# Will this change to a Trainium2 kernel pass its check?

The kernel runs 3 model parts in a row (internvit, dcn, santa) on the 8 cores of one Trainium2 chip. It is written with Tile and Bass and kept as a source tree under src/, which a build step joins into one file. The check builds it, runs it in the instruction-level simulator with the race detector on, and compares the outputs with a reference. The source before the change passes.

## The change

~~~diff
--- a/src/internvit/feed.py
+++ b/src/internvit/feed.py
@@ -4,16 +4,15 @@
 class Up:
     def __init__(self, k, f, m, half):
         self.k, self.f, self.m, self.done, self.out = k, f, m, {}, {}
-        self.h = getattr(m, "h" + half)
+        self.h = [m.hA[:].unsqueeze(1), m.hA1[:].unsqueeze(1)] if half == "A" else [m.hB[:]]
         self.banks = [k.arena.pp[g // 2][:, g % 2, :].rearrange("p (m q) -> p m q", m=4) for g in range(4)]
-    def part(self, g, side=None):
-        k, f = self.k, self.f
+    def part(self, g, i=0):
+        k, f, h, n = self.k, self.f, self.h[i], 128 // len(self.h)
         w = [k.stream.view(f"up{g // 2 * 2 + i}") for i in range(2)]
-        bank, h = self.banks[g].rearrange("p m (s q) -> p m s q", s=2), self.h
-        sides = slice(0, 2) if side is None else slice(side, side + 1)
-        for i in range(4):
-            c = (g % 2 * 4 + i) * P
-            ins = accumulate(k, bank[:, i, sides, :], ((w[j // 4][:, j % 4, c : c + P], h[:, sides, j, :]) for j in range(cfg.KB)))
+        for b in range(4):
+            c = (g % 2 * 4 + b) * P
+            out = self.banks[g][:, b, n * i : n * i + n]
+            ins = accumulate(k, out, ((w[j // 4][:, j % 4, c : c + P], h[:, :, j, :]) for j in range(cfg.KB)))
         self.done[g] = f.pe.tick(ins)
     def gelu(self, g):
         f, nc = self.f, self.k.nc
--- a/src/internvit/mlp.py
+++ b/src/internvit/mlp.py
@@ -16,28 +16,29 @@
         for g in range(4):
             up.part(g, 1)
             up.gelu(g)
-            if g == 1:
+            if g == 2:
                 o = b.project(pp[3][:, 0, :].rearrange("p (k q) -> p k q", k=8))
                 f.finish(o, v.gotB, k.stream.slot("wo0"), k.stream.slot("wo1"))
                 b.residual()
                 f.sp.wait(o, b.x2m)
                 beside(f)
-            if g == 2:
-                b.mean()
-                b.center()
         nc.scalar.preload_act_table_set(LOG_EXP)
+        down(k, f, m, pp[2], up.out, range(2))
+        b.mean()
+        b.center()
+        down(k, f, m, pp[2], up.out, range(2, 5))
         b.variance()
         b.finish()
         b.carry()
         fold(f)
         nc.scalar.preload_act_table_set(GELU)
-        f.finish(up.done[3], m.hA, *(k.stream.slot(f"up{j}") for j in range(4)))
+        f.finish(up.done[3], m.hA, m.hA1, *(k.stream.slot(f"up{j}") for j in range(4)))
         f.finish(b.rsm, pp[3], k.c.eps6)
         f.finish(b.sqm, m.xhB)
         f.finish(b.varied, m.xhB, m.sqB, m.rsB, k.c.ones)
         f.finish(b.carried, m.rsB, m.cB, m.x2B, v.xb, m.db)
         f.finish(up.out[3], pp[0], pp[1])
-        done = down(k, f, m, pp[2], up.out)
+        done = down(k, f, m, pp[2], up.out, range(5, 16))
         share_a(k, f, m, pp[2], done, b.carried)
         f.finish(done, m.hid, *(k.stream.slot(f"down{j}") for j in range(4)))
 def second_up(k, m):
--- a/src/internvit/norm2.py
+++ b/src/internvit/norm2.py
@@ -9,6 +9,7 @@
         self.got = getattr(v, "got" + name)
         for n in ("x2", "c", "xh", "sq", "rs", "h", "s"):
             setattr(self, "t" + n if n in "hs" else n, getattr(m, n + name))
+        self.own = self.th[:] if name == "A" else self.th[:, 0]
     def wide(self, name):
         return wide(self.k.late.block(cfg.N + name, cfg.KB), cfg.OWN)
     def project(self, bank, blocks=range(cfg.KB)):
@@ -45,7 +46,7 @@
         f.dve.wait(self.rsm, self.cg)
         t = f.dve.tick(nc.vector.tensor_mul(self.c[:], self.c[:], self.rs[:].unsqueeze(1).broadcast_to([P, cfg.KB, cfg.OWN])))
         f.dve.wait(t)
-        self.h = f.dve.tick(nc.vector.tensor_add(self.th[:, 0], self.c[:], self.wide("b_m")))
+        self.h = f.dve.tick(nc.vector.tensor_add(self.own, self.c[:], self.wide("b_m")))
         f.finish(self.h, self.th)
     def carry(self):
         f, nc = self.f, self.k.nc
--- a/src/internvit/plan.py
+++ b/src/internvit/plan.py
@@ -39,7 +39,8 @@
     "beat": ([1], F32, 76128),
 }
 MLP = {
-    "hA": ([2, 8, 64], BF16, 79872),
+    "hA": ([8, 64], BF16, 79872),
+    "hA1": ([8, 64], BF16, 80896),
     "xhA": ([8, 64], BF16, 49152),
     "xhB": ([8, 64], BF16, 82944),
     "sqA": ([8, 64], BF16, 50176),
--- a/src/schedule.py
+++ b/src/schedule.py
@@ -29,7 +29,7 @@
     enter.to_owners(line, v.mixa, v.gotA)
     line.settle()
     half_b.run(k, v, m, att)
-    line.to_sibling(m.hA[:, 1], m.hA[:, 0])
+    line.to_sibling(m.hA1[:], m.hA[:])
     enter.to_owners(line, v.mixb, v.gotB)
     line.settle()
     vmlp.first(k, v, m, lambda f: weights.fold(k, f), lambda f: small_loads(k, f, d, s))
--- a/src/setup.py
+++ b/src/setup.py
@@ -30,5 +30,5 @@
     return v, m, d, s
 def arrivals(v, m, d, s):
     parts = [getattr(p, n) for n in ("yT", "x1all", "d2got", "stall", "h2all") for p in d.parts]
-    return [v.srall, v.gotA, v.gotB, *(getattr(m, n + h) for n in "hg" for h in "AB"), *parts, s.st3all, s.yall, *s.every0.values(), *s.every1.values(), s.got0, s.got1, *s.every2a, *s.every2b]
+    return [v.srall, v.gotA, v.gotB, m.hA1, m.hB, m.gA, m.gB, *parts, s.st3all, s.yall, *s.every0.values(), *s.every1.values(), s.got0, s.got1, *s.every2a, *s.every2b]
 
~~~

## Review

The change splits hA into hA and hA1, moves residual, mean and center of half B later, and interleaves down parts with them. The diff shows parts of src/internvit/mlp.py only. How is the whole of that file laid out?

~~~text
$ cat -n src/internvit/mlp.py | sed -n '1,80p'
1	from src.dcn.parts import COLUMNS as PARTS
2	from src.internvit import config as cfg
3	from src.internvit.feed import Up, down
4	from src.internvit.norm2 import Half
5	from src.common.types import ACT, ALU, GELU, LOG_EXP, wide
6	def first(k, v, m, fold, beside):
7	    nc, pp = k.nc, k.arena.pp
8	    k.pid = nc.vector.partition_id()
9	    with k.flows.section("vit_mlp_a") as f:
10	        k.stream.behind_sends(f, "sd0")
11	        nc.scalar.preload_act_table_set(GELU)
12	        b = Half(k, f, v, m, "B", pp[3][:, 1, 0:128], f.dve)
13	        up = Up(k, f, m, "A")
14	        for g in range(4):
15	            up.part(g, 0)
16	        for g in range(4):
17	            up.part(g, 1)
18	            up.gelu(g)
19	            if g == 1:
20	                o = b.project(pp[3][:, 0, :].rearrange("p (k q) -> p k q", k=8))
21	                f.finish(o, v.gotB, k.stream.slot("wo0"), k.stream.slot("wo1"))
22	                b.residual()
23	                f.sp.wait(o, b.x2m)
24	                beside(f)
25	            if g == 2:
26	                b.mean()
27	                b.center()
28	        nc.scalar.preload_act_table_set(LOG_EXP)
29	        b.variance()
30	        b.finish()
31	        b.carry()
32	        fold(f)
33	        nc.scalar.preload_act_table_set(GELU)
34	        f.finish(up.done[3], m.hA, *(k.stream.slot(f"up{j}") for j in range(4)))
35	        f.finish(b.rsm, pp[3], k.c.eps6)
36	        f.finish(b.sqm, m.xhB)
37	        f.finish(b.varied, m.xhB, m.sqB, m.rsB, k.c.ones)
38	        f.finish(b.carried, m.rsB, m.cB, m.x2B, v.xb, m.db)
39	        f.finish(up.out[3], pp[0], pp[1])
40	        done = down(k, f, m, pp[2], up.out)
41	        share_a(k, f, m, pp[2], done, b.carried)
42	        f.finish(done, m.hid, *(k.stream.slot(f"down{j}") for j in range(4)))
43	def second_up(k, m):
44	    pp = k.arena.pp
45	    with k.flows.section("vit_up_b") as f:
46	        up = Up(k, f, m, "B")
47	        for g in range(4):
48	            up.part(g)
49	            up.gelu(g)
50	        f.finish(down(k, f, m, pp[3], up.out, range(3)), pp[3], k.stream.slot("down0"))
51	        f.finish(up.done[3], m.hB, *(k.stream.slot(f"up{j}") for j in range(4)))
52	        f.finish(up.out[3], m.hid, k.late.cols, pp[0], pp[1])
53	def share_a(k, f, m, pair, done, carried):
54	    nc = k.nc
55	    out = pair[:].rearrange("p b (m q) -> p (b m) q", m=4)
56	    ls = wide(k.late.block(cfg.N + "ls_m", cfg.KB), cfg.OWN)
57	    c, x2, s = m.cA, m.x2A, m.sA
58	    f.dve.wait(done, carried)
59	    sent = f.dve.tick(nc.vector.tensor_mul(s[:], out[:, :, 64:128], ls))
60	    f.finish(sent, s)
61	    t = f.dve.tick(nc.vector.tensor_mul(c[:], out[:, :, 0:64], ls))
62	    f.dve.wait(t)
63	    o = f.dve.tick(nc.vector.tensor_add(c[:], c[:], x2[:]))
64	    f.finish(o, c, x2, pair, k.late.cols)
65	    return sent
66	def share_b(k, f, m, pair, done):
67	    nc, dve, act = k.nc, [], []
68	    f.dve.wait(done)
69	    f.act.wait(done)
70	    for bank in (0, 1):
71	        mine, his = slice(4 * bank, 4 * bank + 4), range(4 - 4 * bank, 8 - 4 * bank)
72	        out = [pair[:, i, :].rearrange("p (m q) -> p m q", m=4) for i in (bank, 1 - bank)]
73	        f.dve.wait(*act)
74	        ls = wide(k.late.block(cfg.N + "ls_m", cfg.KB)[:, mine], cfg.OWN)
75	        dve.append(f.dve.tick(nc.vector.tensor_mul(m.cB[:, mine, :], out[0][:, :, 0:64], ls)))
76	        f.act.wait(*dve[:bank])
77	        for i, j in enumerate(his):
78	            ins = nc.scalar.activation(m.sB[:, j, :], out[1][:, i, 64:128], ACT.Identity, scale=k.late.col(cfg.N + "ls_m", j))
79	        act.append(f.act.tick(ins))
80	    f.finish(dve[1], m.cB, pair, k.late.cols)
~~~

The diff shows parts of src/internvit/feed.py only. What does the rest of the file hold, in particular down, gelu and the waits on the pieces of up?

~~~text
$ cat -n src/internvit/feed.py | sed -n '1,80p'
1	from src.internvit import config as cfg
2	from src.common.pe import accumulate
3	from src.common.types import ACT, P
4	class Up:
5	    def __init__(self, k, f, m, half):
6	        self.k, self.f, self.m, self.done, self.out = k, f, m, {}, {}
7	        self.h = getattr(m, "h" + half)
8	        self.banks = [k.arena.pp[g // 2][:, g % 2, :].rearrange("p (m q) -> p m q", m=4) for g in range(4)]
9	    def part(self, g, side=None):
10	        k, f = self.k, self.f
11	        w = [k.stream.view(f"up{g // 2 * 2 + i}") for i in range(2)]
12	        bank, h = self.banks[g].rearrange("p m (s q) -> p m s q", s=2), self.h
13	        sides = slice(0, 2) if side is None else slice(side, side + 1)
14	        for i in range(4):
15	            c = (g % 2 * 4 + i) * P
16	            ins = accumulate(k, bank[:, i, sides, :], ((w[j // 4][:, j % 4, c : c + P], h[:, sides, j, :]) for j in range(cfg.KB)))
17	        self.done[g] = f.pe.tick(ins)
18	    def gelu(self, g):
19	        f, nc = self.f, self.k.nc
20	        f.act.wait(self.done[g])
21	        for i in range(4):
22	            ins = nc.scalar.activation(self.m.hid[:, 4 * g + i, :], self.banks[g][:, i, :], ACT.Gelu_apprx_tanh, bias=self.k.late.col(cfg.N + "b_up", 4 * g + i))
23	        self.out[g] = f.act.tick(ins)
24	def down(k, f, m, pair, hid, blocks=range(16)):
25	    nc = k.nc
26	    out = pair[:].rearrange("p b (m q) -> p (b m) q", m=4)
27	    for j in blocks:
28	        w = k.stream.view(f"down{j // 4}")
29	        if hid:
30	            f.pe.wait(hid[j // 4])
31	        for i in range(8):
32	            ins = nc.tensor.matmul(out[:, i, :], w[:, j % 4, i * P : (i + 1) * P], m.hid[:, j, :], start=j == 0 and i % 4 == 0, stop=j == 15, skip_group_check=True)
33	    return f.pe.tick(ins)
~~~

The down range argument exists already. Hazards to weigh: the arrival guard for hA1, PE order around mean, and PSUM pp[2] start bits. The earlier lines left open what Half does in mean, center, variance and finish. Which engines and tiles do its methods in src/internvit/norm2.py use, and which waits does each hold?

~~~text
$ cat -n src/internvit/norm2.py | sed -n '1,80p'
1	from src.internvit import config as cfg
2	from src.common.norm import center, column_sums, inverse_root
3	from src.common.pe import accumulate
4	from src.common.types import ALU, P, wide
5	class Half:
6	    def __init__(self, k, f, v, m, name, stats, helper):
7	        self.k, self.f, self.v, self.m, self.stats, self.helper = k, f, v, m, stats, helper
8	        self.s = slice(0, 64) if name == "A" else slice(64, 128)
9	        self.got = getattr(v, "got" + name)
10	        for n in ("x2", "c", "xh", "sq", "rs", "h", "s"):
11	            setattr(self, "t" + n if n in "hs" else n, getattr(m, n + name))
12	    def wide(self, name):
13	        return wide(self.k.late.block(cfg.N + name, cfg.KB), cfg.OWN)
14	    def project(self, bank, blocks=range(cfg.KB)):
15	        f, k = self.f, self.k
16	        w = [k.stream.view("wo0"), k.stream.view("wo1")]
17	        for i, m in enumerate(blocks):
18	            ins = accumulate(k, bank[:, i, :], ((w[j // 4][:, j % 4, m * P : (m + 1) * P], self.got[:, j, :]) for j in range(cfg.KB)))
19	        self.projected, self.bank = f.pe.tick(ins), bank
20	        return self.projected
21	    def residual(self, blocks=range(cfg.KB)):
22	        f, nc, v = self.f, self.k.nc, self.v
23	        f.dve.wait(self.projected)
24	        for i, m in enumerate(blocks):
25	            ins = nc.vector.scalar_tensor_tensor(self.x2[:, m, :], self.bank[:, i, :], self.k.late.col(cfg.N + "ls_a", m), v.xb[:, m, self.s], ALU.mult, ALU.add)
26	        self.x2m = f.dve.tick(ins)
27	        self.helper.wait(self.x2m)
28	        copy = nc.scalar.copy if self.helper is f.act else self.helper.eng.tensor_copy
29	        b = slice(blocks[0], blocks[-1] + 1)
30	        self.xhm = self.helper.tick(copy(self.xh[:, b, :], self.x2[:, b, :]))
31	    def mean(self):
32	        self.summed = column_sums(self.k, self.f, self.stats[:, 0:64], self.xh, self.xhm)
33	    def center(self):
34	        f, nc = self.f, self.k.nc
35	        self.cm, self.sqm = center(self.k, f, self.c, self.x2, self.stats[:, 0:64], cfg.D, self.sq, self.helper, self.summed, self.x2m)
36	        f.dve.wait(self.sqm)
37	        self.cg = f.dve.tick(nc.vector.tensor_mul(self.c[:], self.c[:], self.wide("g_m")))
38	    def variance(self, beside=None):
39	        self.varied = column_sums(self.k, self.f, self.stats[:, 64:128], self.sq, self.sqm)
40	        if beside:
41	            beside()
42	        self.rsm = inverse_root(self.k, self.f, self.rs[:], self.stats[:, 64:128], self.k.c.eps6, self.varied, 1.0 / cfg.D)
43	    def finish(self):
44	        f, nc = self.f, self.k.nc
45	        f.dve.wait(self.rsm, self.cg)
46	        t = f.dve.tick(nc.vector.tensor_mul(self.c[:], self.c[:], self.rs[:].unsqueeze(1).broadcast_to([P, cfg.KB, cfg.OWN])))
47	        f.dve.wait(t)
48	        self.h = f.dve.tick(nc.vector.tensor_add(self.th[:, 0], self.c[:], self.wide("b_m")))
49	        f.finish(self.h, self.th)
50	    def carry(self):
51	        f, nc = self.f, self.k.nc
52	        f.dve.wait(self.cm, self.xhm)
53	        self.carried = f.dve.tick(nc.vector.tensor_add(self.x2[:], self.x2[:], wide(self.m.db[:], cfg.OWN)))
~~~

The arrivals list is still unresolved. Where does src define finish, section, and the line object with to_sibling and settle?

~~~text
$ grep -rnE 'def (view|slot|behind_sends|to_sibling|settle|accumulate|finish|wait|tick|section|to_owners|fold)\b|^class ' src
src/internvit/norm2.py:5:class Half:
src/internvit/norm2.py:43:    def finish(self):
src/internvit/feed.py:4:class Up:
src/internvit/enter.py:4:def to_owners(line, mix, got):
src/internvit/attend.py:6:class Attend:
src/internvit/qkv.py:22:class Project:
src/internvit/ln1.py:92:class Turn:
src/dcn/parts.py:4:class Part:
src/dcn/cross0.py:11:class First:
src/dcn/weights.py:3:def fold(k, f):
src/dcn/cross1.py:9:class Second:
src/common/params.py:2:class Pack:
src/common/arena.py:13:class Arena:
src/common/flow.py:4:class Lane:
src/common/flow.py:7:    def tick(self, ins):
src/common/flow.py:11:    def wait(self, *marks):
src/common/flow.py:16:class Flow:
src/common/flow.py:25:    def finish(self, mark, *tensors):
src/common/flow.py:31:class Flows:
src/common/flow.py:39:    def section(self, name):
src/common/stream.py:1:class Stream:
src/common/stream.py:11:    def slot(self, key):
src/common/stream.py:13:    def view(self, key, part=0):
src/common/stream.py:28:    def behind_sends(self, flow, upto):
src/common/exchange.py:6:class Group:
src/common/exchange.py:9:class Line:
src/common/exchange.py:19:    def settle(self, group=None):
src/common/exchange.py:42:    def to_sibling(self, out, mine):
src/common/exchange.py:64:class Exchange:
src/common/pe.py:2:def accumulate(k, out, terms, **flags):
src/common/kernel.py:6:class Kernel:
src/santa/up.py:16:class Norm:
src/build.py:43:class Module:
~~~

Norm2 finishes its own h tile. The diff drops hA from the arrivals list. What does to_sibling order in src/common/exchange.py?

~~~text
$ cat -n src/common/exchange.py | sed -n '1,80p'
1	from collections import Counter
2	from contextlib import contextmanager
3	from concourse import mybir
4	from concourse.replica_groups import get_cc_xor_peer_info, get_hbm_peer
5	from src.common.types import CORES, GROUPS
6	class Group:
7	    def __init__(self, sem):
8	        self.sem, self.broadcasts, self.single, self.sources = sem, 0, Counter(), []
9	class Line:
10	    def __init__(self, tc, cc):
11	        self.tc, self.cc, self.used = tc, cc, 0
12	        self.keep_count()
13	    def _sem(self):
14	        self.used += 1
15	        return self.cc.sems[self.used - 1]
16	    def keep_count(self):
17	        before, self.sent = getattr(self, "sent", None), Group(self._sem())
18	        return before
19	    def settle(self, group=None):
20	        g = group or self.sent
21	        if g.single:
22	            for arm in self.tc.SwitchCoreId([mybir.EngineType.Pool], n=128):
23	                self.cc.wait_inc(g.sem, g.broadcasts + g.single[arm.logical], acquire_for_writing=g.sources, block_collective=True)
24	        else:
25	            self.cc.wait_inc(g.sem, g.broadcasts, acquire_for_writing=g.sources, block_collective=True)
26	        g.broadcasts, g.single, g.sources = 0, Counter(), []
27	    def _broadcast(self, items, kind):
28	        sem, g, total = self._sem(), self.sent, 0
29	        for out, mine, pattern in items:
30	            g.broadcasts += self.tc.nc.gpsimd.remote_dma_broadcast_local_sem_inc
31	            g.sources.append(mine[:])
32	            total += self.cc.remote_dma_broadcast_einops(out[:], mine[:], remote_sem=sem, local_sem=g.sem, **{kind: pattern})
33	        self.cc.wait_inc(sem, total, acquire=[out[:] for out, _, _ in items])
34	    def _single(self, arm, to, out, mine, sem):
35	        g = self.sent
36	        g.single[arm] += bin(to["dma_engine_mask"]).count("1")
37	        self.cc.remote_dma(out, mine, remote_sem=sem, local_sem=g.sem, **to)
38	    def gather(self, *items):
39	        self._broadcast(items, "repeat")
40	    def swap(self, *items):
41	        self._broadcast(items, "rearrange")
42	    def to_sibling(self, out, mine):
43	        sem = self._sem()
44	        self.sent.sources.append(mine)
45	        for arm in self.tc.SwitchCoreId([mybir.EngineType.Pool], n=128):
46	            peer = get_hbm_peer(arm.pa)
47	            to = dict(pid=peer.peer_pid, routing_id=peer.peer_routing_id, dma_engine_mask=peer.peer_dma_mask)
48	            self._single(arm.logical, to, out, mine, sem)
49	        self.cc.wait_inc(sem, 16, acquire=[out])
50	    def to_first(self, *items):
51	        sem = self._sem()
52	        self.sent.sources += [mine for _, mine, _ in items]
53	        route = lambda core, rank, node: get_cc_xor_peer_info(core, rank, node_id_4=node)
54	        total = sum(bin(route(r, r, 0).peer_dma_mask).count("1") for r in range(1, CORES))
55	        for arm in self.tc.SwitchCoreId([mybir.EngineType.Pool], n=128):
56	            rank = arm.logical % CORES
57	            if rank:
58	                peer = route(arm.logical, rank, arm.node_id_4)
59	                to = dict(pid=peer.peer_pid, routing_id=peer.peer_routing_id, dma_engine_mask=peer.peer_dma_mask)
60	                for slot, mine, _ in items:
61	                    self._single(arm.logical, to, slot(rank), mine, sem)
62	            else:
63	                self.cc.wait_inc(sem, total * len(items), acquire=[every[:] for _, _, every in items])
64	class Exchange:
65	    def __init__(self, k):
66	        self.k = k
67	    @contextmanager
68	    def line(self, n, outs):
69	        with self.k.tc.collective(replica_groups=GROUPS, sems=n, shared_outs=outs) as cc:
70	            yield Line(self.k.tc, cc)
~~~

Grep pointed to src/common/flow.py for tick, wait, finish and section. How does a flow release tiles?

~~~text
$ cat -n src/common/flow.py | sed -n '1,80p'
1	from contextlib import contextmanager
2	ENGINES = ("pe", "act", "dve", "pool", "sp")
3	SETS = 3
4	class Lane:
5	    def __init__(self, eng, sem, section):
6	        self.eng, self.sem, self.section, self.n, self.seen = eng, sem, section, 0, {}
7	    def tick(self, ins):
8	        ins.then_inc(self.sem, 1)
9	        self.n += 1
10	        return (self.sem, self.n, self.section)
11	    def wait(self, *marks):
12	        for mark in marks:
13	            if mark is not None and mark[2] == self.section and self.seen.get(id(mark[0]), 0) < mark[1]:
14	                self.seen[id(mark[0])] = mark[1]
15	                self.eng.wait_ge(mark[0], mark[1])
16	class Flow:
17	    def __init__(self, done, lanes, section):
18	        self.done, self.lanes, self.section, self.loads = done, lanes, section, {}
19	        for name, lane in lanes.items():
20	            setattr(self, name, lane)
21	    def load(self, lane, sem, out, in_):
22	        lane.eng.dma_start(out=out, in_=in_).then_inc(sem, 16)
23	        self.loads[sem] = self.loads.get(sem, 0) + 16
24	        return (sem, self.loads[sem], self.section)
25	    def finish(self, mark, *tensors):
26	        self.done.setdefault(mark[:2], []).extend(t[:] for t in tensors)
27	    def end(self, *tensors, lanes=ENGINES):
28	        for name in lanes:
29	            if self.lanes[name].n:
30	                self.finish((self.lanes[name].sem, self.lanes[name].n), *tensors)
31	class Flows:
32	    def __init__(self, tc):
33	        nc = tc.nc
34	        self.tc, self.count = tc, 0
35	        self.engines = dict(pe=nc.tensor, act=nc.scalar, dve=nc.vector, pool=nc.gpsimd, sp=nc.sync)
36	        shared = dict(pool=tc.alloc_semaphore("pool"), sp=None)
37	        self.sems = [shared | {e: tc.alloc_semaphore(f"{e}{i}") for e in ENGINES[:3]} for i in range(SETS)]
38	    @contextmanager
39	    def section(self, name):
40	        sems = self.sems[self.count % SETS]
41	        self.count += 1
42	        done = {}
43	        flow = Flow(done, {e: Lane(self.engines[e], sems[e], self.count) for e in ENGINES}, self.count)
44	        with self.tc.tile_critical(name=name, done=done):
45	            yield flow
46	            for lane in flow.lanes.values():
47	                if lane.n:
48	                    done.setdefault((lane.sem, lane.n), [])
49	            for sem, n in flow.loads.items():
50	                done.setdefault((sem, n), [])
~~~

Norm2 calls center, column_sums and inverse_root. Which engines and waits do these hold in src/common/norm.py?

~~~text
$ cat -n src/common/norm.py | sed -n '1,60p'
1	from src.common.pe import accumulate
2	from src.common.types import ACT, ALU, P
3	def statistics(k, f, st, x, n, *ready):
4	    f.dve.wait(*ready)
5	    width = x.shape[1] // n
6	    for i in range(n):
7	        ins = k.nc.vector.bn_stats(st[:, i, :], x[:, i * width : (i + 1) * width])
8	    return f.dve.tick(ins)
9	def aggregate(k, f, mv, parts):
10	    for out, part in zip(mv, parts, strict=True):
11	        ins = k.nc.vector.bn_aggr(out, part)
12	    return f.dve.tick(ins)
13	def inverse_root(k, f, rs, var, eps, ready, scale=1.0):
14	    nc = k.nc
15	    f.act.wait(ready)
16	    m = f.act.tick(nc.scalar.activation(rs, var, ACT.Ln, bias=eps[:], scale=scale))
17	    f.act.wait(m)
18	    return f.act.tick(nc.scalar.activation(rs, rs, ACT.Exp, scale=-0.5))
19	def column_sums(k, f, out, x, ready):
20	    f.pe.wait(ready)
21	    return f.pe.tick(accumulate(k, out, ((k.c.ones[:], x[:, j, :]) for j in range(x.shape[1]))))
22	def center(k, f, c, x, sums, width, sq, helper, *ready):
23	    nc, n = k.nc, x.shape[1]
24	    f.dve.wait(*ready)
25	    bc = sums.unsqueeze(1).broadcast_to([P, n, sums.shape[1]])
26	    cm = f.dve.tick(nc.vector.scalar_tensor_tensor(c[:], bc, -1.0 / width, x[:], ALU.mult, ALU.add))
27	    helper.wait(cm)
28	    if helper is f.act:
29	        return cm, f.act.tick(nc.scalar.activation(sq[:], c[:], ACT.Square))
30	    return cm, helper.tick(helper.eng.tensor_tensor(sq[:], c[:], c[:], ALU.mult))
~~~

Who calls Up, part or Half elsewhere, and who uses pp[2]?

~~~text
$ grep -rnE 'Up\(|\.part\(|Half\(|k\.sems\.|stream\.(issue|ready|behind_sends)|pp\[2\]' src
src/internvit/mlp.py:10:        k.stream.behind_sends(f, "sd0")
src/internvit/mlp.py:12:        b = Half(k, f, v, m, "B", pp[3][:, 1, 0:128], f.dve)
src/internvit/mlp.py:13:        up = Up(k, f, m, "A")
src/internvit/mlp.py:15:            up.part(g, 0)
src/internvit/mlp.py:17:            up.part(g, 1)
src/internvit/mlp.py:40:        done = down(k, f, m, pp[2], up.out)
src/internvit/mlp.py:41:        share_a(k, f, m, pp[2], done, b.carried)
src/internvit/mlp.py:46:        up = Up(k, f, m, "B")
src/internvit/mlp.py:48:            up.part(g)
src/internvit/half_b.py:19:        k.stream.behind_sends(f, "d23")
src/internvit/half_b.py:21:        a = Half(k, f, v, m, "A", pp[0][:, 1, 0:128], f.dve)
src/internvit/half_b.py:33:        f.finish(att.exps[att.blocks - 1], pp[2])
src/internvit/enter.py:9:        k.stream.issue(f, "c0")
src/internvit/enter.py:11:        vbank = [pp[2][:, i, :].rearrange("p (b c) -> p b c", b=4) for i in range(2)]
src/internvit/enter.py:25:        proj.inverses([pp[2][:, i, :] for i in range(2)], pp[0][:, 0, :])
src/internvit/enter.py:53:        f.finish(att.exps[att.blocks - 1], pp[2])
src/internvit/qkv.py:6:    return k.arena.pp[2][0:ROWS, 1, 0:384]
src/internvit/qkv.py:14:    f.finish(m, v.wraw, v.bsel, v.brow, c.pos, k.arena.pp[2])
src/internvit/ln1.py:12:        v.loaded.append(f.load(f.sp, k.sems.x[i], v.xs[i][:], x[256 * i : 256 * i + 256, :].rearrange("(p t) c -> p t c", t=2)))
src/internvit/ln1.py:16:    xl = f.load(f.act, k.sems.own[0], v.xl[:], x[bass.ds(k.apid * P, P), :])
src/internvit/ln1.py:20:        f.load(f.act, k.sems.early, v.gb[:, i, :], ins[cfg.N + n].rearrange("(p j) -> p j", p=P))
src/internvit/ln1.py:22:        e = f.load(f.act, k.sems.early, v.brow[0:1, b, :], ins[cfg.N + "b_" + n].rearrange("(o c) -> o c", o=1))
src/internvit/ln1.py:25:    weights = [f.load(f.sp, k.sems.w[b], v.wraw[:, b], ins[cfg.N + "w_" + n].rearrange("(p j) c -> p j c", p=P)) for b, n in enumerate("qkv")]
src/internvit/ln1.py:30:    f.finish(k.late.load(f, f.sp, k.sems.late), v.pk1)
src/internvit/ln1.py:36:        k.stream.issue(f, "up0")
src/internvit/ln1.py:40:            own = f.load(f.sp, k.sems.own[1], v.xo[at : at + n, :], rows[bass.ds(k.spid * n, n), :])
src/internvit/ln1.py:71:        out = pp[2][0:ROWS, 0, 0:P]
src/internvit/ln1.py:75:        f.finish(m, v.sr, v.mr, v.t9, v.lnv, v.xl, v.st6, c.eps6, pp[2])
src/schedule.py:17:    att = Attend(k, v, (pp[0], pp[3]), [pp[2][:, i, :] for i in range(2)], [pp[1][:, i, :] for i in range(2)])
src/schedule.py:63:        k.stream.behind_sends(f, "sd3")
src/dcn/cross0.py:14:        self.z = [p.two(k.arena.pp[2][:, j, :]) for j in range(2)]
src/dcn/cross0.py:72:        f.finish(c.crossed, pp[2], d.bc0, d.pk2, d.cols2)
src/dcn/cross0.py:73:        f.finish(c.hidden, pp[2], d.cols2)
src/dcn/finish.py:56:        b = rows(k, f, d, d.parts[1], [pp[2][:, i, :] for i in range(2)], s.every1["B"])
src/dcn/finish.py:58:        f.finish(b, pp[2], k.c.eps5)
src/dcn/weights.py:7:        k.stream.ready(f.dve, key)
src/dcn/weights.py:11:    f.finish(k.tail.load(f, f.sp, k.sems.tail), d.pk2)
src/dcn/weights.py:15:        mark = f.load(f.sp, k.sems.rows, t, row.partition_broadcast(P))
src/dcn/cross1.py:70:            f.finish(o, pp[1], pp[2])
src/santa/mlp.py:12:        norm = Norm(k, f, s, spread(k, f, s, pp[2], b.evacuate), pp[2])
(42 lines in all)
~~~

The lines 15, 17 and 48 of mlp.py are the printed part calls. What do docs say of the start flag and accumulation groups for matmul?

~~~text
$ grep -rnE 'matmul.*(shape|dim|free|size|start)|skip_group_check|(shape|free size).*(moving|rhs)|zero region|accumulation group' docs
(library or docs, not printed)
~~~

Docs lines in 02-psum.md say that a start clears bits, not data, of its bank in the 32-partition quadrants it writes, and that the simulator's group check, for matmuls without skip_group_check=True, allows one open group per bank and quadrant. Section wraps tile_critical and Exchange.line wraps collective. Flow.finish lists tiles under a mark. Which lines in docs explain the entry waits and done marks of a critical section?

~~~text
$ grep -rnE 'tile_critical|done=|boundary|critical section' docs
(library or docs, not printed)
~~~

The grep pointed to 02-tile.md lines 118 to 160. When does an engine wait at a section's tiles with a done table?

~~~text
$ cat -n docs/trainium-docs/programming-models/02-tile.md | sed -n '116,176p'
(library or docs, not printed)
~~~

Docs lines 151 to 154 showed per-instruction entry waits and alias ordering. New out slices have two dimensions while the moving operand has three. Which existing matmul or accumulate operands in src mix ranks?

~~~text
$ grep -rnE 'accumulate\(|tensor\.matmul\(' src
src/internvit/norm2.py:18:            ins = accumulate(k, bank[:, i, :], ((w[j // 4][:, j % 4, m * P : (m + 1) * P], self.got[:, j, :]) for j in range(cfg.KB)))
src/internvit/feed.py:16:            ins = accumulate(k, bank[:, i, sides, :], ((w[j // 4][:, j % 4, c : c + P], h[:, sides, j, :]) for j in range(cfg.KB)))
src/internvit/feed.py:32:            ins = nc.tensor.matmul(out[:, i, :], w[:, j % 4, i * P : (i + 1) * P], m.hid[:, j, :], start=j == 0 and i % 4 == 0, stop=j == 15, skip_group_check=True)
src/internvit/attend.py:20:            ins = nc.tensor.matmul(buf[:, j, :], v.qa[:, h, q : q + P], v.ka[:, h, 512 * j : 512 * j + 512], start=True, stop=True)
src/internvit/attend.py:32:            ins = nc.tensor.matmul(buf[0:72, qb * P : (qb + 1) * P], v.mneg[:, s % 2, qb, :], self.k.c.ident[:], start=True, stop=True)
src/internvit/attend.py:43:        m = f.pe.tick(nc.tensor.matmul(bank, v.ka[:, h, kb * P : (kb + 1) * P], v.qa[:, h, half * cfg.HALF : (half + 1) * cfg.HALF], start=True, stop=True))
src/internvit/attend.py:52:        self.read[n] = f.pe.tick(nc.tensor.matmul(self.mixbanks[s % 2], v.va[:, h, kb, :], v.pT[:, n % RING, :], start=kb == 0, stop=kb == 7))
src/internvit/qkv.py:12:        nc.tensor.matmul(out, v.bsel[:, j, :], v.wraw[:, :, j, :], start=j == 0, stop=False)
src/internvit/qkv.py:13:    m = f.pe.tick(nc.tensor.matmul(out, c.pos[0:1, :], v.brow[0:1, :, :], start=False, stop=False))
src/internvit/qkv.py:32:            ins = nc.tensor.matmul(out, c.neg[:], v.ws[:, :, j, :], start=False, stop=j == cfg.KB - 1)
src/internvit/qkv.py:42:            m = f.pe.tick(nc.tensor.matmul(banks[half], c.invs[:], self.halves[half], start=True, stop=True))
src/internvit/qkv.py:46:            ins = nc.tensor.matmul(columns[:, b : b + 1], self.rows(b // 4, b % 4), c.inv[:], start=True, stop=True)
src/internvit/qkv.py:55:            nc.tensor.matmul(bank, v.ws[:, i, j, :], v.xnT[:, j, s], start=j == 0, stop=False)
src/internvit/qkv.py:60:        m = self.closed[i, half] = f.pe.tick(nc.tensor.matmul(bank, v.lift[:, P * i : P * (i + 1)], self.halves[half], start=False, stop=True))
src/internvit/qkv.py:75:            ins = accumulate(self.k, bank[:, b, :], terms + [(self.rows(half, b), v.lift[:, 2 * P :])])
src/internvit/ln1.py:72:        t = f.pe.tick(nc.tensor.matmul(out, v.t9[:].rearrange("p a b -> p (a b)"), c.ident[:], start=True, stop=True))
src/internvit/ln1.py:105:            ins = nc.tensor.matmul(bank[:, j, :], x[:, j, :], k.c.ident[:], start=True, stop=True)
src/dcn/cross0.py:9:        ins = accumulate(k, bank[:, m, :], ((w[:, j, m * P : (m + 1) * P], rhs(j)) for j in range(n)))
src/dcn/cross0.py:47:            ins = accumulate(k, bank[:, m, :], ((w[:, j, c : c + P], p.h1[:, j, :]) for j in range(2)))
src/dcn/finish.py:17:    z = f.pe.tick(accumulate(k, out, biases + [(p.h2all[:, j, p.block(b)], w3[:, j, :]) for j in range(8)]))
src/dcn/cross1.py:33:        self.shares = f.pe.tick(accumulate(k, self.z2, ((k.c.ident[:], p.d2got[:, r, :]) for r in range(8))))
src/common/norm.py:21:    return f.pe.tick(accumulate(k, out, ((k.c.ones[:], x[:, j, :]) for j in range(x.shape[1]))))
src/common/pe.py:2:def accumulate(k, out, terms, **flags):
src/common/pe.py:5:        ins = k.nc.tensor.matmul(out, lhs, rhs, start=i == 0, stop=i == len(terms) - 1, **flags)
src/common/pe.py:17:        ins = k.nc.tensor.matmul(bank[:, 0:P], k.c.ones[:], k.c.ones[:], start=True, stop=True)
src/santa/down.py:9:        z = f.pe.tick(accumulate(k, bank, ((w[j // 2][:, j % 2, m * P : (m + 1) * P], s.hid[:, j, :]) for j in range(8))))
src/santa/down.py:24:            z = f.pe.tick(accumulate(k, o, ((x, k.c.ident[:]) for x in shares)))
src/santa/up.py:14:            ins = nc.tensor.matmul(bank[:, i, 96 * b : 96 * b + 96], col.broadcast_to([96, P]), c.identf[0:96, 0:96], start=b == 0, stop=b == 1, skip_group_check=True)
src/santa/up.py:32:        return nc.tensor.matmul(banks[m // 2][:, m % 2, 0:192], w[j // 4][:, j % 4, m * P : (m + 1) * P], s.h[:, j, :], start=j == 0 and m % 2 == 0, stop=j == 15, skip_group_check=True)
~~~

The line 12 of qkv.py mixes ranks in the passing kernel. Not shown by any line: an explicit shape rule of matmul and the internals of the collective's list check. The question for the run is whether the changed kernel passes.

## Verdict

1. The change splits hA into hA (79872 to 80896, 8 x 64 x 2 bytes) and hA1 (to 81920), moves half B's projection behind part 2 and its mean behind two down blocks.
2. Arrival: to_sibling acquires hA1, which stands in the arrivals list. The Tile page says that with done= Tile makes a body instruction wait on preceding work that touches its tensors, so part(g, 1) waits. hA stays the send's source for settle, and mlp.py finishes both tiles at up.done[3].
3. PSUM: down opens pp[2]; Up uses pp[0] and pp[1], and the projection and sums use pp[3]. A start clears bits in its own bank only, so pp[2] keeps its sums. Ranges 2, 2 to 5 and 5 to 16 cover 16 blocks once.
4. Waits: down waits for hid[j // 4]. The mean waits for xhm, center for the sums, variance for sqm, and GELU 0 and 1 precede on ACT. There is no cycle.
5. The greatest risk is mixed ranks in matmul; qkv.py line 12 mixes them already. No library rule on ranks was read, so this stays weighed as open but likely harmless.

Forecast: passes.

## The check

~~~text
tile_stack_internvit_dcn_santa.py: 37 modules, 1717 lines
Relative error of output 0 in the simulator: 2.665e-03
Relative error of output 1 in the simulator: 4.486e-03
Relative error of output 2 in the simulator: 5.108e-03
1 passed
~~~

## What the pass rests on

The check passed with relative errors up to 5.108e-03, so the added down calls are ordered in practice. The first of them reads hid, which the ACT engine writes in gelu. Does the race detector in lib judge by order of semaphores or by clock time?

~~~text
$ grep -rnE 'RaceCondition|vector clock|happens.before' lib/concourse
(library or docs, not printed)
~~~

How do lines 9 to 42 of src/internvit/mlp.py read now, and does any PE wait on an ACT mark stand ahead of the first down call?

~~~text
$ cat -n src/internvit/mlp.py | sed -n '6,45p'
6	def first(k, v, m, fold, beside):
7	    nc, pp = k.nc, k.arena.pp
8	    k.pid = nc.vector.partition_id()
9	    with k.flows.section("vit_mlp_a") as f:
10	        k.stream.behind_sends(f, "sd0")
11	        nc.scalar.preload_act_table_set(GELU)
12	        b = Half(k, f, v, m, "B", pp[3][:, 1, 0:128], f.dve)
13	        up = Up(k, f, m, "A")
14	        for g in range(4):
15	            up.part(g, 0)
16	        for g in range(4):
17	            up.part(g, 1)
18	            up.gelu(g)
19	            if g == 2:
20	                o = b.project(pp[3][:, 0, :].rearrange("p (k q) -> p k q", k=8))
21	                f.finish(o, v.gotB, k.stream.slot("wo0"), k.stream.slot("wo1"))
22	                b.residual()
23	                f.sp.wait(o, b.x2m)
24	                beside(f)
25	        nc.scalar.preload_act_table_set(LOG_EXP)
26	        down(k, f, m, pp[2], up.out, range(2))
27	        b.mean()
28	        b.center()
29	        down(k, f, m, pp[2], up.out, range(2, 5))
30	        b.variance()
31	        b.finish()
32	        b.carry()
33	        fold(f)
34	        nc.scalar.preload_act_table_set(GELU)
35	        f.finish(up.done[3], m.hA, m.hA1, *(k.stream.slot(f"up{j}") for j in range(4)))
36	        f.finish(b.rsm, pp[3], k.c.eps6)
37	        f.finish(b.sqm, m.xhB)
38	        f.finish(b.varied, m.xhB, m.sqB, m.rsB, k.c.ones)
39	        f.finish(b.carried, m.rsB, m.cB, m.x2B, v.xb, m.db)
40	        f.finish(up.out[3], pp[0], pp[1])
41	        done = down(k, f, m, pp[2], up.out, range(5, 16))
42	        share_a(k, f, m, pp[2], done, b.carried)
43	        f.finish(done, m.hid, *(k.stream.slot(f"down{j}") for j in range(4)))
44	def second_up(k, m):
45	    pp = k.arena.pp
~~~

The lib lines named RaceCondition without showing how the detector decides. The mlp.py lines show down at line 26 with up.out as its mark source, and a PE wait on an ACT mark ahead of it appears in none of lines 9 to 25. Does the check fail once line 26 passes None instead?

The moved down blocks 0 and 1 at mlp.py line 26 read m.hid on PE, and gelu(0) writes those columns on ACT. Tile does not order the instructions of the section's body against each other, so the wait in feed.py down on hid[j // 4], which is the mark up.out[0], guards this read. With None in place of up.out, blocks 0 and 1 read without it, while block 2 still waits at line 29. The kernel should then fail with a data race on m.hid, even if the GELU has likely finished by then.

~~~diff
--- a/src/internvit/mlp.py
+++ b/src/internvit/mlp.py
@@ -23,7 +23,7 @@
                 f.sp.wait(o, b.x2m)
                 beside(f)
         nc.scalar.preload_act_table_set(LOG_EXP)
-        down(k, f, m, pp[2], up.out, range(2))
+        down(k, f, m, pp[2], None, range(2))
         b.mean()
         b.center()
         down(k, f, m, pp[2], up.out, range(2, 5))
~~~

The likely report is a data race: a RaceCondition between the ACT activation in feed.py gelu that writes m.hid and the PE matmul in feed.py down called from mlp.py line 26.

~~~text
tile_stack_internvit_dcn_santa.py: 37 modules, 1717 lines
E   concourse.bass_interp.WorkerRaceCondition: Worker process crashed during simulation: 3 (exit code 1), 4 (exit code 1), 5 (exit code 1), 6 (exit code 1), 7 (exit code 1), 8 (exit code 1)
E   Worker 3 raised bass_rust.RaceCondition: Single-core race (core 2)
E   READ(timed_kernel/mlp_hid_169) without proper synchronization with prior op WRITE(timed_kernel/mlp_hid_169) which is Activation instruction #84, but this READ is only synchronized with Activation instructions through #83.
E   Prior Instruction I-1757 : ACT Activation wait:S[collective_1_88]>=16 out=[dt.bfloat16@timed_kernel/mlp_hid_169_set:[[2048, 128], [1, 128]]] in=[dt.float32@pp0_set:[[1024, 128], [1, 128]], dt.float32@timed_kernel/vit_cols1_148_set+32:[[64, 128], [1, 1]], 1, 0] func=ActivationFunctionType.Gelu_apprx_tanh  layer=timed_kernel
E   Current Instruction I-1962 :  PE Matmult wait:S[slot_6]>=16 out=[dt.float32@pp2_set:[[1024, 128], [1, 128]]] in=[dt.bfloat16@timed_kernel/mlp_hid_169_set:[[2048, 128], [1, 128]], dt.bfloat16@timed_kernel/ring6_100_set:[[4096, 128], [1, 128]]] start_tensor_calc=True stop_tensor_calc=False tile_size=(128, 128) tile_position=(0, 0)  layer=timed_kernel
E   Prior WRITE AP: PhysicalAccessPattern(ap=[[2048, 128], [1, 128]], offset=0, dtype=dt.bfloat16, dynamic_ap_info=None, memref='timed_kernel/mlp_hid_169', memsetref='timed_kernel/mlp_hid_169_set', shape_register=None, bass_ap=None)
E   Current READ AP: PhysicalAccessPattern(ap=[[2048, 128], [1, 128]], offset=0, dtype=dt.bfloat16, dynamic_ap_info=None, memref='timed_kernel/mlp_hid_169', memsetref='timed_kernel/mlp_hid_169_set', shape_register=None, bass_ap=None)
E   Shadow view of prior WRITE:338
E   Shadow view of current READ:338
E   Prior Instruction Traceback:
E     File "test_sim_stack_internvit_dcn_santa.py", line 1161, in test_tile_stack_internvit_dcn_santa
E       _rtest()
E     File "test_sim_stack_internvit_dcn_santa.py", line 867, in test_tile_stack_internvit_dcn_santa
E       _ret = tile_stack_internvit_dcn_santa_kernel(tc, ins, outs)
E     File "src/main.py:23, in tile_stack_internvit_dcn_santa_kernel
E       schedule__run(k)
E     File "src/schedule.py:21, in schedule__run
E       schedule__internvit(k, line, v, m, d, s, att)
E     File "src/schedule.py:35, in schedule__internvit
E       internvit_mlp__first(k, v, m, lambda f: dcn_weights__fold(k, f), lambda f: schedule__small_loads(k, f, d, s))
E     File "src/internvit/mlp.py:18, in internvit_mlp__first
E       up.gelu(g)
E     File "src/internvit/feed.py:21, in gelu
E       ins = nc.scalar.activation(self.m.hid[:, 4 * g + i, :], self.banks[g][:, i, :], common_types__ACT.Gelu_apprx_tanh, bias=self.k.late.col(internvit_config__N + "b_up", 4 * g + i))
E   Current Instruction Traceback:
E     File "test_sim_stack_internvit_dcn_santa.py", line 1161, in test_tile_stack_internvit_dcn_santa
E       _rtest()
E     File "test_sim_stack_internvit_dcn_santa.py", line 867, in test_tile_stack_internvit_dcn_santa
E       _ret = tile_stack_internvit_dcn_santa_kernel(tc, ins, outs)
E     File "src/main.py:23, in tile_stack_internvit_dcn_santa_kernel
E       schedule__run(k)
E     File "src/schedule.py:21, in schedule__run
E       schedule__internvit(k, line, v, m, d, s, att)
E     File "src/schedule.py:35, in schedule__internvit
E       internvit_mlp__first(k, v, m, lambda f: dcn_weights__fold(k, f), lambda f: schedule__small_loads(k, f, d, s))
E     File "src/internvit/mlp.py:26, in internvit_mlp__first
E       internvit_feed__down(k, f, m, pp[2], None, range(2))
E     File "src/internvit/feed.py:31, in internvit_feed__down
E       ins = nc.tensor.matmul(out[:, i, :], w[:, j % 4, i * common_types__P : (i + 1) * common_types__P], m.hid[:, j, :], start=j == 0 and i % 4 == 0, stop=j == 15, skip_group_check=True)
E   caused by RuntimeError: in instruction I-1962: OpDebugInfo(OpDebugInfoData { op_name: None, tensorizer_id: None, filename: Some("tile_stack_internvit_dcn_santa.py"), lineno: Some(738), bass_funcname: Some("internvit_feed__down"), kernel_name: Some("test_tile_stack_internvit_dcn_santa:timed_kernel"), 
E   (The other workers' errors are in this exception's `raised`, and on stderr.)
1 failed
~~~

## Why

The down call added at src/internvit/mlp.py line 26 makes PE read m.hid for blocks 0 and 1 ahead of half B's mean. In src/internvit/feed.py, down first waits on hid[j // 4], here up.out[0], the mark that gelu(0) leaves on ACT after writing those columns. The changed kernel passed; with None in place of up.out on line 26, worker 3 raised a RaceCondition: the matmul's read of mlp_hid was synchronized with Activation instructions only through #83, while the write was #84. The runs do not isolate the arrival of hA1, the separate PSUM pairs or the later projection. In these versions, within section vit_mlp_a, PE's reads of hid held behind waits on the marks of gelu's writes, and the run without that wait for blocks 0 and 1 failed.

Read before the verdict: src/internvit/mlp.py:1-80, src/internvit/feed.py:1-80, src/internvit/norm2.py:1-80, src/common/exchange.py:1-80, src/common/flow.py:1-80, src/common/norm.py:1-60, docs/trainium-docs/programming-models/02-tile.md:116-176.
